# Will this change to a Trainium2 kernel pass its check?

The kernel runs 3 model parts in a row (vith, stable3, phimoe) on the 8 cores of one Trainium2 chip. It is written with Tile and Bass and kept as a source tree under src/, which a build step joins into one file. The check builds it, runs it in the instruction-level simulator with the race detector on, and compares the outputs with a reference. The source before the change passes.

## The change

~~~diff
--- a/src/common/sections.py
+++ b/src/common/sections.py
@@ -4,10 +4,7 @@
         "qkT P w_o w_up w_down own b_o b_down xo got mix mT h2 h2T x1 all2 hid0 hid1 part0 part1 part2 inbox y0 n1 nT row3 "
         "bcol rows4 angles raw3 w3 tmp3 alln hn w_o3 gates gates_f chosen chosen_b count route pick pick_g back gates_all "
         "chosen_all w_gate0 w_gate1 w_gate1b w_upm cs sn P3a0 P3a1 P3b0 P3b1 part3 y1 qkT3 qk3 v3 mix3 inbox3 mT3 rot turn "
-        "w_dn_b w_dn_a h hall y1b hid_rows sg hid4 hxT yx backs0 backs1 res inbox4 "
-    ).split(),
-    "phimoe_down": (
-        "backs0 backs1 inbox4 res y2 eye w_upm "
+        "w_dn_b w_dn_a h hall y1b hid_rows sg hid4 hxT yx backs0 backs1 res inbox4 y2 "
     ).split(),
 }
 def finished(k, name, a, d):
--- a/src/phimoe/finish.py
+++ b/src/phimoe/finish.py
@@ -14,6 +14,7 @@
     if i == 0:
         pe.wait_ge(s.r_b, 2 * GAIN)
         pe.wait_ge(s.r_m, GAIN)
+        dve.wait_ge(s.r_res, GAIN)
     pe.wait_ge(s.d_free, max(d - 1, 0))
     for r in range(8):
         op = pe.matmul(out, (T.backs0, T.backs1)[i][:, r, :], T.inbox4[:, r, :], start=r == 0, stop=r == 7)
--- a/src/phimoe/further.py
+++ b/src/phimoe/further.py
@@ -1,4 +1,3 @@
-import concourse.bass as bass
 from concourse.kernels.custom_comms import collective
 from src.common.softmax import multiply
 from src.common.types import ALL, BF, FN, OP
@@ -28,20 +27,24 @@
             multiply(k, experts.back_pieces(k, slot, i, c))
             sums = T.part4[:, i, c * 1024 : c * 1024 + 1024].rearrange("p (u n) -> p u n", u=2)
             k.dve.tensor_tensor(sums, slot[:], sums, OP.add)
-def add(k):
+def add(k, y2, out):
     nc, T = k.nc, k.t
     part, total = (nc.dram_tensor(n, [256, 2048], BF) for n in ("further_part", "further_total"))
     nc.sync.dma_start(out=part.rearrange("(i p) n -> p i n", i=2), in_=T.part4[:])
     collective(k.tc, "AllReduce", OP.add, ALL, ins=[part[:, :]], outs=[total[:, :]])
-    nc.sync.dma_start(out=T.extra[:], in_=total.rearrange("(i p) n -> p i n", i=2)[:, :, bass.ds(k.pid * 256, 256)])
-    k.dve.tensor_tensor(T.res[:], T.res[:], T.extra[:], OP.add)
-def passes(k, count, n=1):
+    for i in range(2):
+        rows = slice(128 * i, 128 * i + 128)
+        nc.sync.dma_start(out=T.part4[:, i], in_=total[rows, :])
+        nc.sync.dma_start(out=T.extra[:], in_=y2[i][:, :])
+        k.dve.tensor_tensor(T.extra[:], T.extra[:], T.part4[:, i], OP.add)
+        nc.sync.dma_start(out=out[rows, :], in_=T.extra[:], cond=k.pid == 0)
+def passes(k, count, y2, out, n=1):
     with k.tc.If(count > n * SLOTS, preferred_fallthrough_block=False):
         if n == 1:
             k.dve.memset(k.t.part4[:], 0.0)
         one(k)
         if n < PASSES - 1:
-            passes(k, count, n + 1)
+            passes(k, count, y2, out, n + 1)
         if n == 1:
-            add(k)
+            add(k, y2, out)
 
--- a/src/phimoe/order.py
+++ b/src/phimoe/order.py
@@ -4,21 +4,21 @@
 def first_pass(k, a, d, y1b):
     experts.clear(k)
     a, d = experts.gather(k, a, d)
-    a = held = experts.gates(k, a, d)
-    for h in range(2):
-        a = stable3_finish.fold_rows(k, 1, h, a)
-    stable3_finish.send_second(k, y1b, a)
-    d = experts.hidden(k, d, held)
+    a = experts.gates(k, a, d)
+    d = experts.hidden(k, d, a)
     warm.keep_d(k, d, some(k), 3)
     a = experts.units(k, a, d)
     warm.keep_d(k, d, some(k), 3)
     a, d = experts.down(k, a, d)
     finish.send_experts(k, a, d)
+    for h in range(2):
+        a = stable3_finish.fold_rows(k, 1, h, a)
+    stable3_finish.send_second(k, y1b, a)
     return a, d
 def some(k):
     return k.t.w_upm[:, 0].rearrange("p b n -> p (b n)")[:, :512]
 def output(k, a, d, y2):
-    warm.keep_d(k, d, some(k), 12)
+    warm.keep_d(k, d, some(k), 14)
     for i in range(2):
         d = finish.combine(k, i, d)
         finish.send_output(k, i, d, y2)
--- a/src/phimoe/plan.py
+++ b/src/phimoe/plan.py
@@ -25,7 +25,7 @@
     "sg": (48128, (128, 448), F32, 8, 8),
     "hid4": (29696, (128, 4, 128), BF, 8, 8),
     "hxT": (25600, (128, 16, 128), BF, 8, 8),
-    "yx": (165376, (128, 2048), BF, 9, 9),
+    "yx": (53504, (128, 2048), BF, 8, 9),
     "backs0": (50944, (128, 8, 128), BF, 6, 9),
     "backs1": (162816, (128, 8, 128), BF, 6, 9),
     "inbox4": (200576, (128, 8, 256), BF, 8, 9),
@@ -33,8 +33,8 @@
     "y2": (199552, (128, 2, 256), BF, 8, 9),
     "part4": (143360, (128, 2, 2048), BF, 8, 9),
     "yx2": (151552, (128, 2048), BF, 8, 9),
-    "extra": (155648, (128, 2, 256), BF, 8, 9),
-    "back2": (156672, (128, 256), BF, 8, 9),
+    "extra": (155648, (128, 2048), BF, 8, 9),
+    "back2": (159744, (128, 256), BF, 8, 9),
 }
 EARLY = ["g_p", "b_p", "gates", "gates_all"]
 FIRST = [f"gate0{i}" for i in range(PIECES)] + [f"gate1{i}" for i in range(PIECES - 2)]
--- a/src/schedule.py
+++ b/src/schedule.py
@@ -1,4 +1,4 @@
-from src.common.exchange import GAIN, PAIR_GAIN, SENT
+from src.common.exchange import PAIR_GAIN, SENT
 from src.common.sections import finished
 from src.common.types import BF
 from src.phimoe import further
@@ -8,7 +8,7 @@
 def settle(k):
     s, pool = k.s, k.pool
     vith_sends = (s.t_mix, 1), (s.t_h2, 3), (s.t_n, 2), (s.t_p0, 2), (s.t_p1, 2), (s.t_p2, 2)
-    other_sends = (s.t_q0, 4), (s.t_q1, 4), (s.t_h, 1), (s.t_m, 1), (s.t_y, 7), (s.t_cr, 3), (s.hello, 1)
+    other_sends = (s.t_q0, 4), (s.t_q1, 4), (s.t_h, 1), (s.t_m, 1), (s.t_y, 9), (s.t_cr, 3), (s.hello, 1)
     for sem, n in vith_sends + other_sends:
         pool.wait_ge(sem, SENT * n)
 def store(k, out, src):
@@ -16,37 +16,34 @@
 def store_rows(k, out, rows):
     store(k, out.rearrange("(a b) n -> b a n", b=16), rows[:, :].rearrange("(a b) n -> b a n", b=16))
 def run(k):
-    tc, nc, s, outs, counted = k.tc, k.nc, k.s, k.outs, k.t.count
+    tc, nc, s, outs = k.tc, k.nc, k.s, k.outs
     y0 = nc.dram_tensor("y0_all", [768, 1280], BF, addr_space="Shared")
+    y1 = [nc.dram_tensor(f"y1_{g}", [256, 2560], BF, addr_space="Shared") for g in range(2)]
     y2 = [nc.dram_tensor(f"y2_{i}", [128, 2048], BF, addr_space="Shared") for i in range(2)]
-    y1, y1b = (nc.dram_tensor(n, [256, 2560], BF, addr_space="Shared") for n in ("y1_first", "y1_second"))
-    done = {(s.r_y00, PAIR_GAIN): [y0[:, :]], (s.r_y01, PAIR_GAIN): [y0[:, :]], (s.r_res, GAIN): [k.t.res[:]]}
-    done |= {(s.r_y10, PAIR_GAIN): [y1[:, :]], (s.r_y11, PAIR_GAIN): [y1b[:, :]]}
-    done |= {(s.t_m, SENT): [y1[:, :], y1b[:, :]]}
+    done = {(s.r_y00, PAIR_GAIN): [y0[:, :]], (s.r_y01, PAIR_GAIN): [y0[:, :]]}
+    done |= {(s.r_y10, PAIR_GAIN): [y1[0][:, :]], (s.r_y11, PAIR_GAIN): [y1[1][:, :]]}
+    done |= {(s.t_m, SENT): [y[:, :] for y in y1]}
+    done |= {(s.r_y20, PAIR_GAIN): [y2[0][:, :]], (s.r_y21, PAIR_GAIN): [y2[1][:, :]]}
     with tc.tile_critical(name="main", done=done):
         a, d = vith.front(k)
         a, d = vith.attention(k, a, d)
         a, d = vith.owner(k, a, d)
         a, d = vith.mlp_groups(k, a, d)
         a, d = stable3.first(k, a, d, y0)
-        a, d = stable3.second(k, a, d, y1)
+        a, d = stable3.second(k, a, d, y1[0])
         k.sp.wait_ge(s.t_q1, 4 * SENT)
-        a, d = phimoe.first_pass(k, a, d, y1b)
+        a, d = phimoe.first_pass(k, a, d, y1[1])
+        a, d = phimoe.output(k, a, d, y2)
         settle(k)
         done |= finished(k, "main", a, d)
     store_rows(k, outs[0], y0)
-    store_rows(k, outs[1][:256, :], y1)
-    (count,) = nc.values_load_multi_w_load_instructions(
-        counted[0:1, 0:1], min_val=0, max_val=256, skip_runtime_bounds_check_because="a count of 256 tokens", bass_reorder=False
-    )[1]
-    further.passes(k, count)
-    store_rows(k, outs[1][256:, :], y1b)
-    done = {(s.r_y20, PAIR_GAIN): [y2[0][:, :]], (s.r_y21, PAIR_GAIN): [y2[1][:, :]]}
-    with tc.tile_critical(name="phimoe_down", done=done):
-        a, d = phimoe.output(k, 0, 0, y2)
-        k.pool.wait_ge(s.t_y, 9 * SENT)
-        done |= finished(k, "phimoe_down", a, d)
+    for g in range(2):
+        store_rows(k, outs[1][256 * g : 256 * g + 256, :], y1[g])
     for i in range(2):
         store_rows(k, outs[2][128 * i : 128 * i + 128, :], y2[i])
+    (count,) = nc.values_load_multi_w_load_instructions(
+        k.t.count[0:1, 0:1], min_val=0, max_val=256, skip_runtime_bounds_check_because="a count of 256 tokens", bass_reorder=False
+    )[1]
+    further.passes(k, count, y2, outs[2])
     k.close.close()
 
--- a/src/stable3/plan.py
+++ b/src/stable3/plan.py
@@ -20,9 +20,9 @@
     "v3": (149504, (128, 4, 4, 81), BF, 5, 7),
     "part3": (152576, (128, 2, 2560), BF, 6, 7),
     "y1": (178816, (96, 2560), BF, 7, 9),
-    "y1b": (20480, (96, 2560), BF, 8, 8),
+    "y1b": (20480, (96, 2560), BF, 8, 9),
     "mix3": (4768, (128, 4, 384), BF, 4, 7),
-    "inbox3": (165376, (128, 2, 2560), BF, 5, 8),
+    "inbox3": (165376, (128, 2, 2560), BF, 5, 9),
     "mT3": (175616, (128, 2, 3, 128), BF, 5, 7),
     "rot": (210816, (128, 2, 8, 20), F32, 5, 7),
     "turn": (2848, (128, 2, 8, 20), F32, 5, 7),
~~~

## Review

The diff moves the output stage into the main section, moves yx and the life of y1b and inbox3, and rewrites the extra passes. What does the tile plan in src/phimoe/plan.py place at which bytes and for which stages?

~~~text
$ cat -n src/phimoe/plan.py | sed -n '1,80p'
1	from concourse import mybir
2	from src.common.types import BF, F32
3	from src.phimoe.config import PIECES
4	TENSORS = {
5	    "gates": (8352, (128, 2, 2), BF, 0, 8),
6	    "gates_all": (8896, (128, 2, 16), BF, 0, 8),
7	    "chosen_all": (8960, (128, 2, 16), BF, 4, 8),
8	    "gates_f": (11808, (128, 4), F32, 4, 8),
9	    "chosen": (11840, (128, 4), F32, 4, 8),
10	    "chosen_b": (11872, (128, 4), BF, 4, 8),
11	    "count": (11904, (128, 1), mybir.dt.int32, 4, 8),
12	    "route": (11936, (128, 72), F32, 4, 8),
13	    "pick": (12224, (128, 2, 128), BF, 4, 8),
14	    "pick_g": (12736, (128, 2, 128), BF, 4, 8),
15	    "back": (13248, (128, 256), BF, 4, 8),
16	    "w_gate0": (75776, (128, 16, 448), BF, 3, 8),
17	    "w_gate1": (90112, (128, 12, 448), BF, 3, 8),
18	    "w_gate1b": (100864, (128, 4, 448), BF, 4, 8),
19	    "w_upm": (104448, (128, 2, 16, 448), BF, 4, 8),
20	    "w_dn_b": (62720, (128, 3, 2048), BF, 7, 8),
21	    "w_dn_a": (31744, (128, 4, 2048), BF, 8, 8),
22	    "h": (58624, (64, 2048), BF, 7, 7),
23	    "hall": (190336, (128, 2, 2048), BF, 7, 8),
24	    "hid_rows": (4768, (128, 512), BF, 8, 8),
25	    "sg": (48128, (128, 448), F32, 8, 8),
26	    "hid4": (29696, (128, 4, 128), BF, 8, 8),
27	    "hxT": (25600, (128, 16, 128), BF, 8, 8),
28	    "yx": (165376, (128, 2048), BF, 9, 9),
29	    "backs0": (50944, (128, 8, 128), BF, 6, 9),
30	    "backs1": (162816, (128, 8, 128), BF, 6, 9),
31	    "inbox4": (200576, (128, 8, 256), BF, 8, 9),
32	    "res": (198528, (128, 2, 256), BF, 7, 9),
33	    "y2": (199552, (128, 2, 256), BF, 8, 9),
34	    "part4": (143360, (128, 2, 2048), BF, 8, 9),
35	    "yx2": (151552, (128, 2048), BF, 8, 9),
36	    "extra": (155648, (128, 2, 256), BF, 8, 9),
37	    "back2": (156672, (128, 256), BF, 8, 9),
38	}
39	EARLY = ["g_p", "b_p", "gates", "gates_all"]
40	FIRST = [f"gate0{i}" for i in range(PIECES)] + [f"gate1{i}" for i in range(PIECES - 2)]
41	MIDDLE = [f"gate1{i}" for i in range(PIECES - 2, PIECES)] + [f"up{x}{i}" for i in range(2) for x in range(2)]
42	MIDDLE_B = [f"up{x}{i}" for i in range(2, PIECES) for x in range(2)]
43	LATE_B = [f"dn1{j}" for j in range(3)]
44	LATE_A = [f"dn0{j}{h}" for j in range(3) for h in range(2)] + ["dn03", "dn13"]
~~~

The plan gives yx 4096 bytes a partition at the new 53504, between backs0 (ends 52992) and h (58624), and extra would end at 159744, where back2 starts. What do the combining and sending steps in src/phimoe/finish.py wait on, and on which engines?

~~~text
$ cat -n src/phimoe/finish.py | sed -n '1,70p'
1	from src.common.exchange import GAIN, push
2	from src.common.types import OP
3	from src.phimoe.config import ROWS
4	def send_input(k, after_a):
5	    k.pool.wait_ge(k.s.a_free, after_a)
6	    push(k, k.t.res[:], k.t.y1[ROWS, :2048], k.s.r_res, k.s.t_y, rearrange="R (i p) (S n) -> S (R p) i n", sizes={"i": 2, "S": 8})
7	def send_experts(k, after_a, after_d):
8	    k.pool.wait_ge(k.s.a_free, after_a)
9	    k.pool.wait_ge(k.s.d_free, after_d)
10	    push(k, k.t.inbox4[:], k.t.yx[:], k.s.r_m, k.s.t_m, rearrange="R p (S n) -> S p R n", sizes={"S": 8})
11	def combine(k, i, d):
12	    s, T, pe, dve = k.s, k.t, k.pe, k.dve
13	    out = k.pd[d % 2][:, 0, :256]
14	    if i == 0:
15	        pe.wait_ge(s.r_b, 2 * GAIN)
16	        pe.wait_ge(s.r_m, GAIN)
17	    pe.wait_ge(s.d_free, max(d - 1, 0))
18	    for r in range(8):
19	        op = pe.matmul(out, (T.backs0, T.backs1)[i][:, r, :], T.inbox4[:, r, :], start=r == 0, stop=r == 7)
20	    op.then_inc(s.d_full, 1)
21	    dve.wait_ge(s.d_full, d + 1)
22	    dve.tensor_tensor(T.y2[:, i], out, T.res[:, i], OP.add).then_inc(s.d_free, 1)
23	    return d + 1
24	def send_output(k, i, after_d, y2):
25	    k.pool.wait_ge(k.s.d_free, after_d)
26	    dst = y2[i][:, :].rearrange("p (r n) -> p r n", r=8)
27	    push(k, dst, k.t.y2[:, i], (k.s.r_y20, k.s.r_y21)[i], k.s.t_y, repeat="R p n -> S p R n")
~~~

finish.py passes data by semaphores; res is read on DVE in combine with no wait on r_res while send_input gives it semaphore r_res. Which lines of src/ name the TENSORS tables of tiles, the critical sections and finished?

~~~text
$ grep -rnE 'TENSORS|SECTIONS|finished\(|tile_critical|def keep|PHASE|STAGE' src
src/stable3/plan.py:2:TENSORS = {
src/schedule.py:26:    with tc.tile_critical(name="main", done=done):
src/schedule.py:36:        done |= finished(k, "main", a, d)
src/schedule.py:45:    with tc.tile_critical(name="phimoe_down", done=done):
src/schedule.py:48:        done |= finished(k, "phimoe_down", a, d)
src/common/warm.py:6:def keep_d(k, d, data, count):
src/common/arena.py:2:from src.common.consts import TENSORS as CONSTS
src/common/arena.py:3:from src.phimoe.plan import TENSORS as PHIMOE
src/common/arena.py:4:from src.stable3.plan import TENSORS as STABLE3
src/common/arena.py:5:from src.vith.plan import TENSORS as VITH
src/common/sections.py:13:def finished(k, name, a, d):
src/common/consts.py:3:TENSORS = {
src/vith/plan.py:2:TENSORS = {
src/phimoe/plan.py:4:TENSORS = {
~~~

src/common/arena.py collects the four TENSORS tables. How does it place tiles and what overlap check does it make on bytes and stages?

~~~text
$ cat -n src/common/arena.py | sed -n '1,60p'
1	from concourse import mybir
2	from src.common.consts import TENSORS as CONSTS
3	from src.phimoe.plan import TENSORS as PHIMOE
4	from src.stable3.plan import TENSORS as STABLE3
5	from src.vith.plan import TENSORS as VITH
6	BASE, END = 16640, 229344
7	TABLE = {**CONSTS, **VITH, **STABLE3, **PHIMOE}
8	def size(shape, dtype):
9	    n = mybir.dt.size(dtype)
10	    for d in shape[1:]:
11	        n *= d
12	    return n
13	def check_plan():
14	    rows = [(o, o + size(sh, dt), a, b, n) for n, (o, sh, dt, a, b) in TABLE.items()]
15	    for i, (lo, hi, a, b, n) in enumerate(rows):
16	        assert lo % 32 == 0 and BASE + hi <= END, (n, lo, hi)
17	        for lo2, hi2, a2, b2, m in rows[:i]:
18	            assert hi <= lo2 or hi2 <= lo or b < a2 or b2 < a, f"{n} {lo}-{hi} phases {a}-{b} and {m} {lo2}-{hi2} phases {a2}-{b2}"
19	def place(k):
20	    check_plan()
21	    nc = k.nc
22	    k.close.enter_context(nc.sbuf_tensor("arena", [128, END - BASE], mybir.dt.uint8))
23	    k.t = type("Tensors", (), {})()
24	    for name, (offset, shape, dtype, _, _) in TABLE.items():
25	        setattr(k.t, name, nc.alloc_sbuf_tensor_at(name, list(shape), dtype, offset=BASE + offset))
26	    k.pa, k.pd = ([nc.alloc_psum_tensor(f"{r}{i}", [128, 2, 512], mybir.dt.float32) for i in range(2)] for r in ("pa", "pd"))
~~~

The stage ranges of y1b and inbox3 grow in src/stable3/plan.py. Which other stable3 tiles share their bytes and that of the new yx?

~~~text
$ cat -n src/stable3/plan.py | sed -n '1,60p'
1	from src.common.types import BF, F32
2	TENSORS = {
3	    "row3": (9856, (128, 2, 480), BF, 2, 7),
4	    "bcol": (11776, (128, 20, 32), BF, 0, 2),
5	    "cs": (15616, (128, 4, 20), BF, 0, 7),
6	    "sn": (15776, (128, 4, 20), BF, 0, 7),
7	    "angles": (15936, (128, 2, 4, 10), BF, 0, 7),
8	    "raw3": (101376, (128, 3, 2, 10, 320), BF, 0, 3),
9	    "w3": (31744, (128, 10, 3, 320), BF, 2, 7),
10	    "tmp3": (195456, (128, 2, 960), F32, 2, 3),
11	    "alln": (190336, (128, 2, 8, 10, 32), BF, 4, 6),
12	    "hn": (200576, (128, 10, 512), BF, 4, 7),
13	    "w_o3": (16384, (128, 3, 2560), BF, 5, 7),
14	    "P3a0": (53504, (128, 2, 384), BF, 5, 7),
15	    "P3a1": (55040, (128, 2, 384), BF, 5, 7),
16	    "P3b0": (56576, (128, 2, 512), BF, 5, 7),
17	    "P3b1": (186496, (128, 2, 512), BF, 6, 7),
18	    "qkT3": (133120, (128, 8, 512), BF, 5, 7),
19	    "qk3": (141312, (128, 4, 8, 128), BF, 5, 7),
20	    "v3": (149504, (128, 4, 4, 81), BF, 5, 7),
21	    "part3": (152576, (128, 2, 2560), BF, 6, 7),
22	    "y1": (178816, (96, 2560), BF, 7, 9),
23	    "y1b": (20480, (96, 2560), BF, 8, 8),
24	    "mix3": (4768, (128, 4, 384), BF, 4, 7),
25	    "inbox3": (165376, (128, 2, 2560), BF, 5, 8),
26	    "mT3": (175616, (128, 2, 3, 128), BF, 5, 7),
27	    "rot": (210816, (128, 2, 8, 20), F32, 5, 7),
28	    "turn": (2848, (128, 2, 8, 20), F32, 5, 7),
29	}
30	SMALL = ["g_s", "b_s", "cos", "sin"]
31	EARLY = ["q0", "q1", "k0", "k1", "v0", "v1"]
32	LATE = ["w_o30", "w_o31", "w_o32"]
~~~

The diff puts yx at 53504 from stage 8 on. Which vith tiles lie at 53504 to 57600 and until which stage?

~~~text
$ cat -n src/vith/plan.py | sed -n '1,70p'
1	from src.common.types import BF, F32
2	TENSORS = {
3	    "b_qkv": (2848, (1, 3, 160), BF, 0, 0),
4	    "row_qkv": (3808, (1, 3, 160), BF, 0, 0),
5	    "hT": (16384, (128, 10, 768), BF, 0, 0),
6	    "xn": (31744, (128, 2, 1280), BF, 0, 0),
7	    "w_raw": (44544, (128, 3, 10, 160), BF, 0, 0),
8	    "w_qkv": (54144, (128, 3, 10, 160), BF, 0, 0),
9	    "xs": (190336, (128, 6, 1280), BF, 0, 0),
10	    "qk": (36864, (128, 6, 4, 128), BF, 0, 1),
11	    "v": (63744, (128, 6, 2, 81), BF, 0, 1),
12	    "qkT": (65696, (128, 4, 768), BF, 0, 1),
13	    "P": (16384, (128, 2, 6, 768), BF, 1, 1),
14	    "w_o": (75776, (128, 10, 1280), BF, 0, 2),
15	    "w_up": (139776, (128, 10, 640), BF, 0, 4),
16	    "w_down": (152576, (128, 5, 1280), BF, 0, 5),
17	    "own": (165376, (96, 1280), BF, 0, 2),
18	    "b_o": (205696, (96, 1280), BF, 0, 2),
19	    "b_down": (208256, (96, 1280), BF, 0, 3),
20	    "xo": (190336, (96, 1280), F32, 1, 2),
21	    "got": (167936, (96, 8, 160), BF, 1, 2),
22	    "mix": (170496, (128, 6, 160), BF, 1, 2),
23	    "mT": (172416, (128, 10, 96), BF, 2, 2),
24	    "h2": (174336, (96, 1280), BF, 2, 2),
25	    "h2T": (176896, (128, 3, 10, 2, 16), BF, 2, 4),
26	    "x1": (178816, (96, 1280), F32, 2, 6),
27	    "all2": (16384, (128, 3, 8, 10, 2, 16), BF, 2, 4),
28	    "hid0": (50944, (128, 5, 256), BF, 3, 5),
29	    "hid1": (53504, (128, 5, 256), BF, 3, 4),
30	    "part0": (56064, (128, 1280), BF, 3, 4),
31	    "part1": (58624, (128, 1280), BF, 3, 6),
32	    "part2": (61184, (128, 1280), BF, 3, 6),
33	    "inbox": (64256, (128, 2, 2, 1280), BF, 3, 6),
34	    "y0": (183936, (96, 1280), BF, 3, 8),
35	    "n1": (186496, (96, 1280), BF, 3, 5),
36	    "nT": (189056, (128, 2, 10, 32), BF, 3, 6),
37	}
38	FIRST = ["x0", "x1", "g_a", "b_a", "w_k", "w_v", "b_k", "b_v", "x2", "x3", "x4", "x5", "b_q", "w_q"]
39	SECOND = [f"own{t}" for t in range(6)] + ["g_m", "b_m", "b_up", "b_o", "b_down"]
40	W_O = ["w_o0", "w_o1"]
41	THIRD = ["w_up", "w_down"]
~~~

The tables show 53504 to 57600 used by P3a0, P3a1, P3b0 through stage 7, by hid1 and part0 through stage 4, by w_raw and w_qkv in stage 0, and hn at 200576 to 210816 through stage 7 under inbox4. The change moves fold_rows behind send_experts. Where in src/stable3/order.py do the parts leave?

~~~text
$ cat -n src/stable3/order.py | sed -n '1,80p'
1	from src.common import warm
2	from src.common.exchange import SENT
3	from src.common.types import FN
4	from src.phimoe import finish as phimoe_finish
5	from src.phimoe import load as phimoe_load
6	from src.phimoe import norm as phimoe_norm
7	from src.phimoe import route
8	from src.stable3 import attend, finish, out_proj, qkv
9	from src.vith import finish as vith_finish
10	from src.vith import mlp
11	from src.vith import order as vith_order
12	def chunk(k, i, c, a, d, held):
13	    if c % 2 == 0:
14	        return out_proj.project(k, i, c, a, held), d
15	    d = out_proj.project(k, i, c, d, held)
16	    out_proj.send(k, i, c // 2, a, d)
17	    return a, d
18	def scores(k, i, a, d, cols):
19	    for b in range(2):
20	        d = attend.row_max(k, i, b, d, cols)
21	    return d
22	def weights(k, i, a, lifted):
23	    for b in range(2):
24	        a = attend.weights(k, i, b, a, lifted)
25	    return a
26	def pair(k, t, a, d, **extra):
27	    u = t + 1
28	    def also(place, a, d):
29	        return extra[place](a, d) if place in extra else (a, d)
30	    a = qkv.project(k, "qk", t, a)
31	    rows = a
32	    a = qkv.project(k, "v", t, a)
33	    qkv.rotate(k, t, rows)
34	    d = also("v", a, d)[1]
35	    qkv.project(k, "qk", u, a + 1, range(5))
36	    cols = qkv.columns(k, t, a)
37	    if t == 0:
38	        warm.table(k, FN.Exp)
39	    a = rows = qkv.project(k, "qk", u, a + 1, range(5, 10))
40	    a, d = also("qk", a, d)
41	    d = scored = scores(k, t, a, d, cols)
42	    a, d = also("scores", a, d)
43	    a = qkv.project(k, "v", u, a)
44	    if t == 2:
45	        phimoe_load.late(k, a)
46	    qkv.rotate(k, u, rows)
47	    d = lifted = attend.lift_tile(k, t, d, scored)
48	    a = weighed = weights(k, t, a, lifted)
49	    a = cols = qkv.columns(k, u, a)
50	    a, d = also("weights", a, d)
51	    d = mixed = attend.values(k, t, d, weighed)
52	    a, d = also("values", a, d)
53	    d = scored = scores(k, u, a, d, cols)
54	    a = flipped = out_proj.flip_mix(k, t, a, mixed)
55	    a, d = also("mix", a, d)
56	    a, d = chunk(k, t, 0, a, d, flipped)
57	    d = lifted = attend.lift_tile(k, u, d, scored)
58	    if t == 0:
59	        k.act.wait_ge(k.s.t_p0, 2 * SENT)
60	    a, d = chunk(k, t, 1, a, d, flipped)
61	    a = weighed = weights(k, u, a, lifted)
62	    a, d = chunk(k, t, 2, a, d, flipped)
63	    d = mixed = attend.values(k, u, d, weighed)
64	    a, d = chunk(k, t, 3, a, d, flipped)
65	    a = flipped = out_proj.flip_mix(k, u, a, mixed)
66	    for c in range(4):
67	        a, d = chunk(k, u, c, a, d, flipped)
68	        if t == 0 and c == 1:
69	            qkv.order_tokens(k, 1)
70	    return a, d
71	def first(k, a, d, y0):
72	    held = a
73	    def fold(a, d):
74	        d = vith_order.fold(k, 1, d)
75	        vith_finish.norm_group(k, 8, 1, d)
76	        return a, d
77	    def tokens(a, d):
78	        return a, vith_finish.flip_group(k, 8, 1, d)
79	    def down(i):
80	        def part(a, d):
~~~

The lines of first go on past line 80, and those of second follow. Where do second's sends of h, y1 and res stand?

~~~text
$ cat -n src/stable3/order.py | sed -n '79,140p'
79	    def down(i):
80	        def part(a, d):
81	            a, d = mlp.down(k, 2, i, a, d, held)
82	            mlp.send(k, 2, i, a, d)
83	            return a, d
84	        return part
85	    a, d = pair(k, 0, a, d, v=fold, weights=down(0), values=tokens, mix=down(1))
86	    d = vith_order.fold(k, 2, d)
87	    phimoe_load.late_b(k, d)
88	    k.pool.wait_ge(k.s.d_free, d)
89	    for u, n in ((1, 2), (0, 1)):
90	        vith_finish.send_rows(k, y0, u, n)
91	    route.send(k)
92	    return a, d
93	def second(k, a, d, y1):
94	    rows = []
95	    def fold(a, d):
96	        a = finish.fold_rows(k, 0, len(rows), a)
97	        rows.append(a)
98	        if len(rows) == 2:
99	            finish.give_credit(k, a)
100	            phimoe_finish.send_input(k, a)
101	        return a, d
102	    def norm(a, d):
103	        phimoe_norm.root(k, 9, rows)
104	        return a, d
105	    def send(a, d):
106	        phimoe_norm.send(k, 9)
107	        return a, d
108	    a, d = pair(k, 2, a, d, qk=fold, scores=fold, weights=norm, values=send)
109	    finish.send_first(k, y1, rows[1])
110	    return a, d
~~~

A push to inbox4 at 200576 would land over hn on a peer. Which lines of src/ read or write hn, hall, h and wait on r_h, r_in2 and r_in3?

~~~text
$ grep -rnE 'T\.hn|t\.hn|hall|T\.h\b|t\.h\b|r_h\b|r_in[23]|cr2|tmp3|SLOTS|PASSES|inbox4|ROWS|t\.rot|T\.rot\b' src
src/stable3/plan.py:10:    "tmp3": (195456, (128, 2, 960), F32, 2, 3),
src/stable3/finish.py:5:    pe.wait_ge((s.r_in2, s.r_in3)[h], 2 * GAIN * (g + 1))
src/stable3/finish.py:19:    credit(k, k.s.cr2)
src/stable3/weights.py:13:    tmp = T.tmp3[:, j % 2].rearrange("p (s c) -> p s c", s=3)
src/stable3/out_proj.py:42:        k.pool.wait_ge(s.cr2, GAIN)
src/stable3/out_proj.py:45:    scatter_tile(k, T.inbox3[:, i % 2, cols], T.part3[:, i % 2, cols], (s.r_in2, s.r_in3)[h], (s.t_q0, s.t_q1)[i % 2])
src/stable3/qkv.py:13:        k.pool.tensor_copy(T.hn[:, :, t * 128 : t * 128 + 128].rearrange("p j (r q) -> p j r q", r=8), src).then_inc(s.hn, 1)
src/stable3/qkv.py:36:        tokens = T.hn[:, j, t * 128 : t * 128 + 128]
src/stable3/qkv.py:51:        rot, rest = (x.rearrange("p (s h) e -> p s h e", s=2) for x in (T.rot[:, t % 2], T.qk3[:, t]))
src/stable3/qkv.py:58:    rot, turn = T.rot[:, t % 2], T.turn
src/common/sections.py:5:        "bcol rows4 angles raw3 w3 tmp3 alln hn w_o3 gates gates_f chosen chosen_b count route pick pick_g back gates_all "
src/common/sections.py:7:        "w_dn_b w_dn_a h hall y1b hid_rows sg hid4 hxT yx backs0 backs1 res inbox4 "
src/common/sections.py:10:        "backs0 backs1 inbox4 res y2 eye w_upm "
src/common/sems.py:14:    "r_in0", "r_in1", "r_in2", "r_in3", "r_m",
src/common/sems.py:15:    "r_n1", "r_n2", "r_h", "r_b", "r_res",
src/common/sems.py:19:    "cr0", "cr2", "hello",
src/vith/norm2.py:8:ROWS = slice(0, 96)
src/vith/norm2.py:11:    return norm.part(k, n, k.t.x1[:], ROWS, 1280, range(2 * c, 2 * c + 2))
src/vith/norm2.py:13:    norm.root(k, n, ROWS, last)
src/vith/norm2.py:14:    norm.center(k, n, k.t.x1[:], ROWS, k.t.h2[:])
src/vith/norm2.py:25:    flip(k, halves[0], T.h2[:], ROWS, range(4), 10).then_inc(s.a_full, 1)
src/vith/norm2.py:27:    flip(k, halves[1], T.h2[:], ROWS, range(4, 10), 10).then_inc(s.d_full, 1)
src/vith/out_proj.py:5:ROWS = slice(0, 96)
src/vith/out_proj.py:23:    flip(k, halves[0], src, ROWS, range(5), 10).then_inc(s.a_full, 1)
src/vith/out_proj.py:25:    flip(k, halves[1], src, ROWS, range(5, 10), 10).then_inc(s.d_full, 1)
src/vith/out_proj.py:41:            op = pe.matmul(ps[ROWS, u, :320], T.mT[:, j, :], T.w_o[:, j, lo : lo + 320], start=j == 0, stop=j == 9)
src/vith/out_proj.py:46:    k.dve.tensor_tensor(x1, ps[ROWS, :, :320], xo, OP.add).then_inc(s.d_free, 1)
src/vith/embed.py:4:ROWS = slice(0, 128)
src/vith/embed.py:8:    norm.root(k, t, ROWS, norm.part(k, t, k.t.xs[:, t], ROWS, 1280, range(4)))
src/vith/embed.py:11:    norm.center(k, t, k.t.xs[:, t], ROWS, k.t.xn[:, t % 2])
src/vith/embed.py:18:        op = flip(k, blocks(slot[:, u : u + 1], 5, 128), k.t.xn[:, t % 2], ROWS, range(5 * u, 5 * u + 5), 10)
src/phimoe/experts.py:12:            yield slot[:, 0, j * 128 : j * 128 + 128], T.hall[:, i, 4 * q + j :: 16], T.pick[:, i, :], i == 0, i == 1
src/phimoe/experts.py:65:    k.pe.wait_ge(s.r_h, GAIN)
src/phimoe/norm.py:3:from src.phimoe.config import ROWS
src/phimoe/norm.py:7:        last = norm.part(k, n, k.t.y1[ROWS, :2048], ROWS, 2048, [c])
src/phimoe/norm.py:8:    norm.root(k, n, ROWS, last)
src/phimoe/norm.py:12:    norm.center(k, n, k.t.y1[ROWS, :2048], ROWS, k.t.h[ROWS, :])
src/phimoe/norm.py:14:    push(k, k.t.hall[:], k.t.h[ROWS, :], k.s.r_h, k.s.t_h, repeat="R (i p) n -> S (R p) i n", sizes={"i": 2})
src/phimoe/config.py:2:SLOTS = 64
src/phimoe/config.py:3:PASSES = 4
(53 lines in all)
~~~

fold_rows waits on r_in2 and r_in3, and the change moves it behind send_experts. h leaves within second at the place values, after the v projection of tile 3 was issued. What does the send in src/phimoe/norm.py wait for, and on which engine is h written?

~~~text
$ cat -n src/phimoe/norm.py | sed -n '1,30p'
1	from src.common import norm
2	from src.common.exchange import SENT, push
3	from src.phimoe.config import ROWS
4	def root(k, n, after_a):
5	    for c in range(4):
6	        k.dve.wait_ge(k.s.a_free, after_a[c // 2])
7	        last = norm.part(k, n, k.t.y1[ROWS, :2048], ROWS, 2048, [c])
8	    norm.root(k, n, ROWS, last)
9	def send(k, n):
10	    for sem in (k.s.t_p1, k.s.t_p2):
11	        k.dve.wait_ge(sem, 2 * SENT)
12	    norm.center(k, n, k.t.y1[ROWS, :2048], ROWS, k.t.h[ROWS, :])
13	    k.pool.wait_ge(k.s.n_xn, n + 1)
14	    push(k, k.t.hall[:], k.t.h[ROWS, :], k.s.r_h, k.s.t_h, repeat="R (i p) n -> S (R p) i n", sizes={"i": 2})
~~~

PE reads hn in src/stable3/qkv.py line 38 and a peer's inbox4 push may land on it. Which engine runs columns and rotate, between the last hn reads and the send of h?

~~~text
$ cat -n src/stable3/qkv.py | sed -n '1,78p'
1	from concourse import mybir
2	from src.common.exchange import GAIN
3	from src.common.flip import blocks
4	from src.common.stream import N
5	from src.common.types import OP
6	from src.stable3.config import HEADS, KT
7	I32, ONE = mybir.dt.int32, 0x3F80
8	def order_tokens(k, g):
9	    s, T = k.s, k.t
10	    k.pool.wait_ge((s.r_n1, s.r_n2)[g], GAIN)
11	    for t in range(2 * g, 2 * g + 2):
12	        src = T.alln[:, g, :, :, t % 2 * 16 : t % 2 * 16 + 16].rearrange("p r j q -> p j r q")
13	        k.pool.tensor_copy(T.hn[:, :, t * 128 : t * 128 + 128].rearrange("p j (r q) -> p j r q", r=8), src).then_inc(s.hn, 1)
14	def prepare(k, after_a):
15	    T, pool = k.t, k.pool
16	    pool.memset(T.mix3[:, :, 320:], 0.0)
17	    for n in ("cos", "sin"):
18	        pool.wait_ge(k.s.ld[N[n] % 16], 16 * (N[n] // 16 + 1))
19	    for h in range(2):
20	        half = slice(h * 10, h * 10 + 10)
21	        pool.tensor_copy(T.cs[:, :, half], T.angles[:, 0])
22	        pool.tensor_scalar(T.sn[:, :, half], T.angles[:, 1], 2.0 * h - 1.0, None, OP.mult)
23	    pool.wait_ge(k.s.a_full, after_a)
24	    pool.memset(T.v3[:, :, :, 80:81], 1.0)
25	    pool.memset(T.qk3[:, :, :HEADS, 80:82].bitcast(I32), 0)
26	    pool.memset(T.qk3[:, :, HEADS:, 80:82].bitcast(I32), ONE)
27	    pool.memset(T.qk3[:, :, :, 82:].bitcast(I32), 0).then_inc(k.s.cst_d, 1)
28	def project(k, part, t, n, js=range(KT)):
29	    s, T, pe, act = k.s, k.t, k.pe, k.act
30	    slot, parts = k.pa[n % 2], {"qk": (0, 1), "v": (2,)}[part]
31	    if js[0] == 0:
32	        pe.wait_ge(s.hn, t + 1)
33	        pe.wait_ge(s.cb_d, 10)
34	        pe.wait_ge(s.a_free, max(n - 1, 0))
35	    for j in js:
36	        tokens = T.hn[:, j, t * 128 : t * 128 + 128]
37	        for u, x in enumerate(parts):
38	            pe.matmul(slot[:, u, :320], tokens, T.w3[:, j, x], start=j == 0, stop=False)
39	    if js[-1] < KT - 1:
40	        return n
41	    for u, x in enumerate(parts):
42	        op = pe.matmul(slot[:, u, :320], T.rows4[:], T.row3[:, :, x * 160 : x * 160 + 160], start=False, stop=True)
43	    op.then_inc(s.a_full, 1)
44	    act.wait_ge(s.cst_d, 3)
45	    act.wait_ge(s.a_full, n + 1)
46	    heads = slot[:, : len(parts), :320].rearrange("p s (h e) -> p s h e", e=80)
47	    if part == "v":
48	        act.copy(T.v3[:, t, :, :80], heads[:, 0]).then_inc(s.a_free, 1)
49	    else:
50	        act.wait_ge(s.rp, 2 * max(t - 1, 0))
51	        rot, rest = (x.rearrange("p (s h) e -> p s h e", s=2) for x in (T.rot[:, t % 2], T.qk3[:, t]))
52	        act.copy(rot, heads[:, :, :, :20])
53	        act.copy(rest[:, :, :, 20:80], heads[:, :, :, 20:]).then_inc(s.a_free, 1)
54	    return n + 1
55	def rotate(k, t, after_a):
56	    s, T, dve = k.s, k.t, k.dve
57	    cs, sn = (x[:, t, :].unsqueeze(1).to_broadcast([128, 8, 20]) for x in (T.cs, T.sn))
58	    rot, turn = T.rot[:, t % 2], T.turn
59	    dve.wait_ge(s.cst_d, 3)
60	    dve.wait_ge(s.a_free, after_a)
61	    dve.wait_ge(s.rp, 2 * t)
62	    dve.tensor_tensor(turn[:, 0], rot, cs, OP.mult)
63	    dve.tensor_tensor(turn[:, 1, :, :10], rot[:, :, 10:], sn[:, :, :10], OP.mult)
64	    dve.tensor_tensor(turn[:, 1, :, 10:], rot[:, :, :10], sn[:, :, 10:], OP.mult).then_inc(s.rp, 1)
65	    dve.wait_ge(s.rp, 2 * t + 1)
66	    dve.tensor_tensor(T.qk3[:, t, :, :20], turn[:, 0], turn[:, 1], OP.add).then_inc(s.rp, 1)
67	def columns(k, t, a):
68	    s, T = k.s, k.t
69	    out = blocks(k.pa[a % 2], 8, 128)
70	    k.pe.wait_ge(s.rp, 2 * t + 2)
71	    k.pe.wait_ge(s.a_free, max(a - 1, 0))
72	    for i in range(8):
73	        op = k.pe.transpose(out[:, i, :], T.qk3[:, t, i, :], T.eye[:])
74	    op.then_inc(s.a_full, 1)
75	    k.act.wait_ge(s.a_full, a + 1)
76	    k.act.copy(T.qkT3[:, :, t * 128 : t * 128 + 128], out).then_inc(s.a_free, 1)
77	    return a + 1
~~~

norm.send writes h on DVE and Pool pushes it after n_xn. The hn reads of tile 3 on PE precede attend.values of tile 2. Does attend.values itself make DVE wait on that PE work before the center?

~~~text
$ cat -n src/stable3/attend.py | sed -n '1,48p'
1	from src.common.flip import blocks
2	from src.common.softmax import exp_scores, lift, multiply, neg_max, weigh
3	from src.common.types import AX
4	from src.stable3.config import HEADS
5	def tile(x, h, i):
6	    return x[:, h, i * 128 : i * 128 + 128]
7	def weights_of(k, i, b):
8	    T = k.t
9	    return ((T.P3a0, T.P3a1), (T.P3b0, T.P3b1))[i % 2][b]
10	def row_max(k, i, b, d, after_a):
11	    T, ps, n = k.t, k.pd[d % 2], (i + 1) * 128
12	    k.pe.wait_ge(k.s.a_free, after_a)
13	    pieces = []
14	    for x in range(2):
15	        h = 2 * b + x
16	        pieces.append((ps[:, x, :n], tile(T.qkT3, h, i), T.qkT3[:, HEADS + h, :n], True, False))
17	        pieces.append((ps[:, x, n - 128 : n], T.eye[:], T.low[:], False, True))
18	    return neg_max(k, d, pieces, ps[:, :, :n], T.qk3[:, i, 2 * b : 2 * b + 2, 80], AX.X)
19	def lift_tile(k, i, d, scored):
20	    T, flat = k.t, blocks(k.pd[d % 2], 4, 128)
21	    return lift(k, d, max(scored, d - 1), flat, [T.qk3[:, i, h, :] for h in range(HEADS)], flat, T.qkT3[:, :HEADS, i * 128 : i * 128 + 128])
22	def weights(k, i, b, a, after_d):
23	    T, ps, n = k.t, k.pa[a % 2], (i + 1) * 128
24	    k.pe.wait_ge(k.s.d_free, after_d)
25	    pieces = []
26	    for x in range(2):
27	        h = 2 * b + x
28	        for j in range(i + 1):
29	            pieces.append((ps[:, x, j * 128 : j * 128 + 128], tile(T.qkT3, HEADS + h, j), tile(T.qkT3, h, i), True, j < i))
30	        pieces.append((ps[:, x, n - 128 : n], T.eye[:], T.lowT[:], False, True))
31	    return exp_scores(k, a, pieces, [(weights_of(k, i, b)[:, :, :n], ps[:, :, :n])])
32	def values(k, i, d, after_a):
33	    s, T, pe = k.s, k.t, k.pe
34	    sums = k.pd[d % 2][:, 0, :324].rearrange("p (h e) -> p h e", e=81)
35	    pe.wait_ge(s.a_free, after_a)
36	    pe.wait_ge(s.d_free, max(d - 1, 0))
37	    pieces = [(sums[:, h, :], tile(weights_of(k, i, h // 2), h % 2, j), T.v3[:, j, h, :], j == 0, j == i) for h in range(HEADS) for j in range(i + 1)]
38	    multiply(k, pieces).then_inc(s.d_full, 1)
39	    return weigh(k, d, 2 + i, sums, 4, T.mix3[:, i, :320].rearrange("p (h e) -> p h e", e=80))
~~~

attend.py line 39 returns weigh(k, d, ...) right after the PE signal on d_full; the DVE wait inside that helper, in src/common/softmax.py, was not shown, so it stays likely. The rule for the semaphore of a skipped cond transfer on Sync was not shown either.

## Verdict

1. The change puts output into main, sends experts before y1b, moves yx to 53504 and adds the further sum to outs[2].
2. yx ends at 53504 + 4096 = 57600. backs0 ends at 52992, h starts at 58624, P3a0, P3a1 and P3b0 end with stage 7, and hid1 and part0 with stage 4. inbox3 (165376 to 175616) no longer meets yx. extra ends at 155648 + 4096 = 159744, where back2 starts.
3. send_experts no longer follows the waits of fold_rows in first_pass on r_in2 and r_in3. A peer's push to inbox4 could meet hn. gather still waits for r_h, and h is centred on DVE after lift_tile and values, which PE issues behind the last hn reads. The DVE wait in weigh was not shown, so this is likely closed.
4. The entry of the old done that tied res to r_res is replaced by dve.wait_ge(r_res) at the head of combine for i == 0.
5. t_y: 7 + 2 = 9 sends, awaited by Pool after output's two sends. d is now carried on; combine waits for d - 1.
6. y2 is in the main list, the y2 DRAM pair in done.
7. In add, a skipped conditional DMA is weighed as a low risk. Rows and columns of total and y2 agree.
8. Step 3 weighs most and likely comes out safe.

Forecast: passes.

## The check

~~~text
tile_stack_vith_stable3_phimoe.py: 45 modules, 1682 lines
Relative error of output 0 in the simulator: 3.509e-03
Relative error of output 1 in the simulator: 5.019e-03
Relative error of output 2 in the simulator: 6.047e-03
1 passed
~~~

## What the pass rests on

The check answered that the changed kernel passes, with relative errors of 3.509e-03, 5.019e-03 and 6.047e-03; it did not say why. The old done listed r_res for res and the new one does not, so combine carries the wait itself. What does the check report when that single DVE wait is taken away?

In combine of src/phimoe/finish.py, dve.wait_ge(s.r_res, GAIN) holds DVE until every core's push by send_input has landed in res. The changed src/schedule.py no longer lists r_res in done, and output now runs inside main, where Tile does not order the body against itself. The waits on r_b and r_m cover backs0, backs1 and inbox4, pushed with other semaphores. Without the wait, the tensor_tensor that reads res should be unordered with the remote writes, a data race, although the bytes have likely arrived by then.

~~~diff
--- a/src/phimoe/finish.py
+++ b/src/phimoe/finish.py
@@ -14,7 +14,6 @@
     if i == 0:
         pe.wait_ge(s.r_b, 2 * GAIN)
         pe.wait_ge(s.r_m, GAIN)
-        dve.wait_ge(s.r_res, GAIN)
     pe.wait_ge(s.d_free, max(d - 1, 0))
     for r in range(8):
         op = pe.matmul(out, (T.backs0, T.backs1)[i][:, r, :], T.inbox4[:, r, :], start=r == 0, stop=r == 7)
~~~

The build should succeed and the run should end with a RaceCondition from the race detector between the remote DMA write of res and the DVE tensor_tensor in combine that reads res.

~~~text
tile_stack_vith_stable3_phimoe.py: 45 modules, 1681 lines
E   concourse.bass_interp.WorkerRaceCondition: Worker process crashed during simulation: 1 (exit code 1), 3 (exit code 1), 4 (exit code 1), 6 (exit code 1), 7 (exit code 1)
E   Worker 1 raised bass_rust.RaceCondition: Multi-core race on timed_kernel/res_196: prior op issued by core 2, current op issued by core 0 (detected on core 0)
E   READ(timed_kernel/res_196) without proper synchronization with prior op WRITE(timed_kernel/res_196) that updates r_res to 2, but this READ only waited on r_res >= 0.
E   Prior Instruction I-2628 :  PL RemoteDMABroadcastHostgenTriggerAnt wait:S[a_free]>=88 out=[dt.bfloat16@timed_kernel/res_196_set:[[512, 128], [1, 512]]] in=[dt.bfloat16@timed_kernel/y1_162_set+81920:[[2560, 32], [1, 2048]]] contiguous_bytes=512 remote_sem=135 remote_sem_name=r_res local_sem_update=SyncUpdate(sync_type='semaphore', id=146, ant_name='t_y', update_mode='sem-add-imm', update_value=16, update_reg=None) src_stride_d=512 src_stride_i=4194304 src_stride_j=262144 dst_stride_s=4194304 dst_stride_i=512 dst_stride_j=262144 dim_i=2 dim_j=16 dst_shared=False cce=0 cce_dtype=0 replica_group_size=8 port_peer_only=False  layer=timed_kernel
E   Current Instruction I-3221 : DVE TensorTensor wait:S[d_full]>=67 out=[dt.bfloat16@timed_kernel/y2_197_set:[[512, 128], [1, 256]]] in=[dt.float32@pd0_set:[[1024, 128], [1, 256]], dt.bfloat16@timed_kernel/res_196_set:[[512, 128], [1, 256]]] op=AluOpType.add  update:S[d_free]++1 layer=timed_kernel
E   Prior WRITE AP: PhysicalAccessPattern(ap=[[512, 16], [256, 2], [1, 256]], offset=16384, dtype=dt.bfloat16, dynamic_ap_info=None, memref='timed_kernel/res_196', memsetref='timed_kernel/res_196_set', shape_register=None, bass_ap=None)
E   Current READ AP: PhysicalAccessPattern(ap=[[512, 128], [1, 256]], offset=0, dtype=dt.bfloat16, dynamic_ap_info=None, memref='timed_kernel/res_196', memsetref='timed_kernel/res_196_set', shape_register=None, bass_ap=None)
E   Shadow view of prior WRITE:1612
E   Shadow view of current READ:2022
E   Prior Instruction Traceback:
E     File "test_sim_stack_vith_stable3_phimoe.py", line 1161, in test_tile_stack_vith_stable3_phimoe
E       _rtest()
E     File "test_sim_stack_vith_stable3_phimoe.py", line 867, in test_tile_stack_vith_stable3_phimoe
E       _ret = tile_stack_vith_stable3_phimoe_kernel(tc, ins, outs)
E     File "src/main.py:13, in tile_stack_vith_stable3_phimoe_kernel
E       schedule__run(common_kernel__open_kernel(tc, ins, outs))
E     File "src/schedule.py:33, in schedule__run
E       a, d = stable3_order__second(k, a, d, y1[0])
E     File "src/stable3/order.py:108, in stable3_order__second
E       a, d = stable3_order__pair(k, 2, a, d, qk=fold, scores=fold, weights=norm, values=send)
E     File "src/stable3/order.py:42, in stable3_order__pair
E       a, d = also("scores", a, d)
E     File "src/stable3/order.py:29, in also
E       return extra[place](a, d) if place in extra else (a, d)
E     File "src/stable3/order.py:100, in fold
E       phimoe_finish__send_input(k, a)
E     File "src/phimoe/finish.py:6, in phimoe_finish__send_input
E       common_exchange__push(k, k.t.res[:], k.t.y1[phimoe_config__ROWS, :2048], k.s.r_res, k.s.t_y, rearrange="R (i p) (S n) -> S (R p) i n", sizes={"i": 2, "S": 8})
E     File "src/common/exchange.py:8, in common_exchange__push
E       k.pool.remote_dma_broadcast_einops(dst, src, recv, sent, **pattern)
E     File "concourse/bass.py", line 830, in remote_dma_broadcast_einops
E   Current Instruction Traceback:
E     File "test_sim_stack_vith_stable3_phimoe.py", line 1161, in test_tile_stack_vith_stable3_phimoe
E       _rtest()
E     File "test_sim_stack_vith_stable3_phimoe.py", line 867, in test_tile_stack_vith_stable3_phimoe
E       _ret = tile_stack_vith_stable3_phimoe_kernel(tc, ins, outs)
E     File "src/main.py:13, in tile_stack_vith_stable3_phimoe_kernel
E       schedule__run(common_kernel__open_kernel(tc, ins, outs))
E     File "src/schedule.py:36, in schedule__run
...
E     File "src/phimoe/finish.py:22, in phimoe_finish__combine
E       dve.tensor_tensor(T.y2[:, i], out, T.res[:, i], common_types__OP.add).then_inc(s.d_free, 1)
E   caused by RuntimeError: in instruction I-3221: OpDebugInfo(OpDebugInfoData { op_name: None, tensorizer_id: None, filename: Some("tile_stack_vith_stable3_phimoe.py"), lineno: Some(592), bass_funcname: Some("phimoe_finish__combine"), kernel_name: Some("test_tile_stack_vith_stable3_phimoe:timed_kernel"), 
E   (The other workers' errors are in this exception's `raised`, and on stderr.)
1 failed
~~~

## Why

The change moves output into the main section and drops the r_res entry from done in src/schedule.py. Instead, combine in src/phimoe/finish.py makes DVE wait for r_res at GAIN before it reads res, which send_input fills by a push from Pool. The changed kernel passed; with only that wait removed, worker 1 raised RaceCondition: the DVE read of res had waited only on r_res >= 0, against a write issued by core 2. The runs do not isolate what keeps the inbox4 push clear of hn, the new place of yx, or the conditional second write of outs[2]. In these versions the read of res held where r_res was tied to it, by the done entry before the change and by the DVE wait after it, and failed with neither.

Read before the verdict: src/phimoe/plan.py:1-80, src/phimoe/finish.py:1-70, src/common/arena.py:1-60, src/stable3/plan.py:1-60, src/vith/plan.py:1-70, src/stable3/order.py:1-80, src/stable3/order.py:79-140, src/phimoe/norm.py:1-30, src/stable3/qkv.py:1-78, src/stable3/attend.py:1-48.
